# Will this change to a Trainium2 kernel pass its check?

The kernel runs 3 model parts in a row (vith, minicpm2, bitnet) on the 8 cores of one Trainium2 chip. It is written with Tile and Bass and kept as a source tree under src/, which a build step joins into one file. The check builds it, runs it in the instruction-level simulator with the race detector on, and compares the outputs with a reference. The source before the change passes.

## The change

~~~diff
--- a/src/bitnet/plan.py
+++ b/src/bitnet/plan.py
@@ -16,13 +16,13 @@
     Load("b_wu", "bitnet_w_up", "(p k) n -> p k n"),
 ]
 def plan(a):
-    a.buf("b_kn", (P, PAIRS // 4, 4, c.HD), BF16, "v_qkv", "v_ffnB")
+    a.buf("b_kn", (P, PAIRS // 4, 4, c.HD), BF16, "v_qkv", "m_ffnA2")
     a.buf("b_kT", (P, PAIRS, PAST), BF16, "v_out", "b_attn")
     a.buf("b_vn", (PAST, PAIRS, c.HD), BF16, "m_qkvB", "b_attn")
     a.buf("b_wqkv", (P, c.TILES, Q_OWN + 2 * KV_OWN), BF16, "m_qkvA", "b_qkv")
-    a.buf("b_wo", (P, c.TILES, Q_OWN), BF16, "m_ffnB", "b_out")
+    a.buf("b_wo", (P, c.TILES, Q_OWN), BF16, "m_ffnA", "b_out")
     a.buf("b_wg", (P, c.TILES, FF_OWN), BF16, "m_ffnB", "b_ffn")
-    a.buf("b_wu", (P, c.TILES, FF_OWN), BF16, "b_out", "b_ffn", over="v_hidden")
+    a.buf("b_wu", (P, c.TILES, FF_OWN), BF16, "b_attn", "b_ffn")
     a.buf("b_wd", (c.FF_P, CORES, c.FF_TILES, Q_OWN), BF16, "b_attn", "end")
     a.buf("b_rope", (P, P), BF16, "start", "b_attn")
     a.buf("b_gm", (c.T, Q_OWN), BF16, "start", "b_out")
--- a/src/common/down.py
+++ b/src/common/down.py
@@ -7,10 +7,9 @@
 def hidden(k, cfg, g, f):
     last = f == cfg.FF_TILES - 1
     return k.buf(f"{cfg.name}_last{g.name}")[:] if last else k.buf(f"{cfg.name}_hid{g.name}")[:, f, :]
-def partial(k, cfg, g, w, w_tile, part):
-    nc, tokens, hid = k.nc, g.tokens, [hidden(k, cfg, g, f) for f in range(cfg.FF_TILES)]
-    tiles = (*(k.buf(f"{cfg.name}_{n}{g.name}") for n in ("hid", "last")), w_tile, part)
-    for a in range(0, cfg.TILES, PAIR):
+def partial(k, name, moving, w, buffers, part):
+    nc, (rows, tokens), n = k.nc, moving[0].shape, part.shape[2]
+    for a in range(0, n, PAIR):
         bank, acc = k.banks.whole("mm", (P, PAIR, tokens))
         out = part[:, :, a : a + PAIR, :].rearrange("p s m t -> p m s t")
         moved = acc.rearrange("p m (s t) -> p m s t", s=CORES)
@@ -18,14 +17,18 @@
             groups = []
             for m in range(PAIR):
                 cols = slice((a + m) * P, (a + m + 1) * P)
-                groups.append((acc[:, m, :], [(w[: cfg.FF_P, f, cols], hid[f]) for f in range(cfg.FF_TILES)]))
+                groups.append((acc[:, m, :], [(w[:rows, i, cols], x) for i, x in enumerate(moving)]))
             if not a:
                 return accumulate_last(nc, groups)
             return [accumulate(nc, *g) for g in groups][-1]
         def move(on_dve):
             return nc.vector.tensor_copy(out, moved) if on_dve else nc.scalar.copy(out, moved)
-        k.pipeline.step("down", (bank, *tiles), fill, move)
+        k.pipeline.step(name, (bank, *buffers, part), fill, move)
         yield
+def project(k, cfg, g, w, w_tile, part):
+    moving = [hidden(k, cfg, g, f) for f in range(cfg.FF_TILES)]
+    buffers = [k.buf(f"{cfg.name}_{n}{g.name}") for n in ("hid", "last")]
+    yield from partial(k, "down", moving, w, (*buffers, w_tile), part)
 def folded(k, recv):
     tiles, mine = recv.shape[2], recv.shape[3]
     acc = k.bank("ac", (P, tiles, mine))
--- a/src/common/softmax.py
+++ b/src/common/softmax.py
@@ -21,7 +21,7 @@
         k.nc.tensor.transpose(ps[:, b, :], it.p[:, b * P : (b + 1) * P], k.buf("ident")[:])
     it.pT = k.scratch((P, 4, P), BF16, "pT", 2)
     k.copy(it.pT[:, : it.blocks, :], ps)
-def attend(k, cfg, chunks, blocks_of, scores, values, out_of, done):
+def attend(k, cfg, chunks, blocks_of, scores, values, out_of, done=lambda t: None):
     heads = cfg.HEADS
     items = [Item(t, h, blocks_of(t)) for t in chunks for h in range(heads)]
     rows = {t: Rows(k, cfg, out_of(t)) for t in chunks}
--- a/src/minicpm2/attention.py
+++ b/src/minicpm2/attention.py
@@ -1,6 +1,5 @@
 from src.common import softmax
-from src.common.dims import CORES, P
-from src.common.exchange import box, scatter_mix
+from src.common.dims import P
 from src.minicpm2.config import C as c
 def query(k, h):
     rows = slice(c.HD, P) if h == 1 else slice(0, c.HD)
@@ -15,9 +14,5 @@
         nc.tensor.matmul(ps[:, here], lhsT=k.buf("ident")[:], rhs=k.buf("causal")[:], start=False, stop=True)
     def out_of(t):
         return mix[:, t - g.first, :].rearrange("p (h e) -> p h e", h=c.HEADS)
-    def done(t):
-        if t == g.range[-1]:
-            out = box(k, f"{g.name}1", CORES, c.COLS)[: g.mine]
-            scatter_mix(k, out, mix[:])
-    yield from softmax.attend(k, c, g.range, lambda t: t + 1, scores, lambda it, b: k.buf("m_v")[:, b, :], out_of, done)
+    yield from softmax.attend(k, c, g.range, lambda t: t + 1, scores, lambda it, b: k.buf("m_v")[:, b, :], out_of)
 
--- a/src/minicpm2/config.py
+++ b/src/minicpm2/config.py
@@ -3,4 +3,5 @@
 TURNED = 32
 Q, K = C.COLS, C.HD
 IN_TILES = 10
+MIX_P, MIX_TILES = 96, Q // 96
 
--- a/src/minicpm2/ffn.py
+++ b/src/minicpm2/ffn.py
@@ -26,7 +26,7 @@
         yield
 def run(k, g):
     yield from up(k, g)
-    yield from down.partial(k, c, g, k.buf("m_wdown"), k.buf("m_wdown"), k.buf("m_part"))
+    yield from down.project(k, c, g, k.buf("m_wdown"), k.buf("m_wdown"), k.buf("m_part"))
 def send(k, g):
     scatter_tiles(k, arrived(k, g), k.buf("m_part")[:])
 def arrived(k, g):
--- a/src/minicpm2/out_proj.py
+++ b/src/minicpm2/out_proj.py
@@ -1,10 +1,27 @@
-from src.common import norms, residual, vectors
-from src.common.dims import CORES
-from src.common.exchange import box, tiles
+from src.common import down, norms, vectors
+from src.common.dims import BF16, CORES, OWN, P
+from src.common.exchange import box, scatter_tiles, tiles
+from src.common.residual import add_scaled
 from src.minicpm2.config import C as c
+from src.minicpm2.config import MIX_P, MIX_TILES
+def turn(k, g):
+    mix, out = k.buf(f"m_mix{g.name}"), k.buf(f"m_mixT{g.name}")
+    ps = k.bank("tr", (MIX_P, MIX_TILES, g.tokens), BF16)
+    for t in range(g.chunks):
+        for i in range(MIX_TILES):
+            k.nc.tensor.transpose(ps[:, i, t * P : (t + 1) * P], mix[:, t, i * MIX_P : (i + 1) * MIX_P], k.buf("ident")[:])
+    for i in range(MIX_TILES):
+        by_owner = out[:, i, :].rearrange("p (r t j) -> p t r j", r=CORES, j=OWN)
+        k.copy(by_owner, ps[:, i, :].rearrange("p (t r j) -> p t r j", r=CORES, j=OWN))
 def project(k, g):
-    mix = box(k, f"{g.name}1", c.D)[: g.mine]
-    yield from residual.project(k, c, mix, [k.buf("m_wo0"), k.buf("m_wo1")], k.buf(f"m_mixT{g.name}"), k.buf(f"m_x{g.name}")[:], k.buf(f"m_x1{g.name}")[:])
+    turn(k, g)
+    yield
+    mixT, w, part = k.buf(f"m_mixT{g.name}"), k.buf("m_wo"), k.buf("m_sum")
+    yield from down.partial(k, "out", [mixT[:, i, :] for i in range(MIX_TILES)], w, (mixT, w), part)
+    scatter_tiles(k, box(k, f"{g.name}1", CORES, c.TILES, g.mine), part[:])
+def finish(k, g):
+    acc = down.folded(k, box(k, f"{g.name}1", CORES, c.TILES, g.mine))
+    add_scaled(k, k.buf(f"m_x1{g.name}")[:], acc, c.Y_SCALE, k.buf(f"m_x{g.name}")[:])
 def normalize(k, g):
     x1, h2 = k.buf(f"m_x1{g.name}")[:], k.buf(f"m_h2{g.name}")[:]
     k.nc.vector.tensor_mul(h2, x1, norms.over_tokens(vectors.cols(k, "minicpm2_g_m"), g.mine))
--- a/src/minicpm2/plan.py
+++ b/src/minicpm2/plan.py
@@ -3,16 +3,17 @@
 from src.common.groups import GROUPS
 from src.common.stream import Load
 from src.minicpm2.config import C as c
-from src.minicpm2.config import K, Q, TURNED
+from src.minicpm2.config import K, MIX_P, MIX_TILES, Q, TURNED
 ALL = ("core_a", "core_b", "hbm")
 SHARDS = {f"minicpm2_{n}": (None, ALL) for n in ("w_q", "w_k", "w_v", "w_gate", "w_up")}
-SHARDS["minicpm2_w_down"] = (ALL, None)
+SHARDS |= {f"minicpm2_{n}": (ALL, None) for n in ("w_o", "w_down")}
 VECTORS = [("minicpm2_g_a", c.TILES, P), ("minicpm2_g_m", c.TILES, P)]
 LOADS = [
     Load("m_wqkv", "minicpm2_w_q", cols=(0, Q)),
     Load("m_wqkv", "minicpm2_w_k", cols=(Q, Q + K)),
     Load("m_wqkv", "minicpm2_w_v", cols=(Q + K, Q + 2 * K)),
 ]
+OUT_LOADS = [Load("m_wo", "minicpm2_w_o", p=MIX_P)]
 DOWN_LOADS = [Load("m_wdown", "minicpm2_w_down", p=c.FF_P)]
 PHASES = {"A": ("v_ffnB", "m_qkvA", "m_qkvB", "m_ffnA", "m_ffnB"), "B": ("m_qkvA", "m_qkvB", "m_ffnA2", "b_attn", "b_out")}
 def plan(a):
@@ -21,9 +22,9 @@
     a.buf("m_perm", (P, P), BF16, "start", "m_qkvB")
     a.buf("m_sign", (P, 3), F32, "start", "v_attn")
     a.buf("m_wqkv", (P, c.TILES, Q + 2 * K), BF16, "v_qkv", "m_qkvB")
-    for half in range(2):
-        a.buf(f"m_wo{half}", (P, c.TILES // 2, c.D), BF16, "v_out", "m_ffnA2")
-    a.buf("m_wgu", (P, 2, c.TILES, c.FF_TILES * c.FF_P), BF16, "m_qkvA", "b_attn", over="v_hidden")
+    a.buf("m_wo", (MIX_P, MIX_TILES, c.D), BF16, "v_qkv", "m_ffnA2")
+    a.buf("m_sum", (P, CORES, c.TILES, GROUPS[0].mine), BF16, "m_qkvB", "m_ffnA2")
+    a.buf("m_wgu", (P, 2, c.TILES, c.FF_TILES * c.FF_P), BF16, "v_out", "b_attn")
     a.buf("m_wdown", (c.FF_P, c.FF_TILES, c.D), BF16, "v_ffnA", "b_out")
     a.buf("m_qA", (P, c.T), BF16, "m_qkvA", "m_qkvB")
     a.buf("m_qB", (c.HD, c.T), BF16, "m_qkvA", "m_qkvB")
@@ -35,16 +36,12 @@
         a.buf(f"m_x{g.name}", (P, c.TILES, n), BF16, arrive, "m_ffnA2")
         a.buf(f"m_h{g.name}", (P, c.TILES, n), BF16, arrive, attn)
         a.buf(f"m_mix{g.name}", (P, g.chunks, c.COLS), BF16, attn, out)
-        a.buf(f"m_mixT{g.name}", (P, c.TILES, n), BF16, out, out)
+        a.buf(f"m_mixT{g.name}", (MIX_P, MIX_TILES, g.tokens), BF16, out, out)
         a.buf(f"m_x1{g.name}", (P, c.TILES, n), F32, out, leave)
         a.buf(f"m_h2{g.name}", (P, c.TILES, n), BF16, out, ffn)
         down.plan(a, c, g, *{"A": ("m_ffnA", "m_ffnA"), "B": ("m_ffnB2", "b_out")}[g.name])
         a.buf(f"m_y{g.name}", (P, c.TILES, n), BF16, leave, "b_ffn")
         a.buf(f"m_rows{g.name}", (n, c.D + (1024 if g is GROUPS[0] else 0)), BF16, leave, "b_ffn")
-def load_out(k, stream, half):
-    tile, n = k.buf(f"m_wo{half}"), c.TILES // 2
-    src = k.ins["minicpm2_w_o"].rearrange("(p k) n -> p k n", p=P)[:, half * n : (half + 1) * n, :]
-    stream.fill(tile, [(tile[:], src)])
 def load_hidden(k, stream):
     tile = k.buf("m_wgu")
     copies = [(tile[:, i], k.ins[n].rearrange("(k p) n -> p k n", p=P)) for i, n in enumerate(("minicpm2_w_gate", "minicpm2_w_up"))]
--- a/src/schedule.py
+++ b/src/schedule.py
@@ -78,33 +78,29 @@
 WINDOWS = [
     900, *[430] * 7,
     *[350] * 3, *[300] * 4,
-    *[350] * 4, *[350] * 5, *[400] * 7,
+    *[400] * 3, *[280] * 4, *[250] * 7,
     500, 400, 400, 400, 700, 700, *[400] * 4, *[400] * 6, 0,
 ]
 def load_later(k, stream):
     issue = lambda loads: lambda: stream.issue(loads)
-    out = lambda half: lambda: m_plan.load_out(k, stream, half)
     hidden, values, down = (lambda f=f: f(k, stream) for f in (m_plan.load_hidden, b_cache.load_values, b_plan.load_down))
-    first, b = (out(0), out(1), hidden, issue(m_plan.DOWN_LOADS)), b_plan.LOADS
+    first, b = (hidden, issue(m_plan.DOWN_LOADS)), b_plan.LOADS
     stream.later(WINDOWS, *first, issue(b[:3]), values, issue(b[3:4]), issue(b[4:5]), issue(b[5:]), down)
 def vith_middle(k, stream):
     b_cache.load_keys(k, stream)
-    stream.issue(m_plan.LOADS)
+    stream.issue(m_plan.LOADS + m_plan.OUT_LOADS)
     load_later(k, stream)
-    run(v_attention.run(k))
+    run(weave(v_attention.run(k), *spread(v_ffn.fold_bias(k), 1)))
     stream.window()
     run(v_out_proj.project(k, A))
     run(weave(v_out_proj.normalize(k, A), *spread(v_out_proj.project(k, B), 1)))
     k.keys = b_cache.turn_keys(k)
-    fill = chain(call(v_ffn.fold_bias, k), limit(k.keys, 5))
-    run(weave(v_out_proj.normalize(k, B), *spread(fill, 1, times=3, count=2)))
-    keep_warm(k, 2)
+    run(weave(v_out_proj.normalize(k, B), *spread(limit(k.keys, 5), 1, times=3, count=2)))
 def vith_to_minicpm2(k, stream):
     scale = m_qkv.scale_weights(k)
     run(weave(v_ffn.run(k, A), *spread(stream.windows(7), 2), *spread(scale, 1, times=6, count=2)))
     first = chain(call(v_handover.finish, k, A), m_norm_in.run(k, A))
     run(weave(v_ffn.run(k, B), (5, first, 2), (6, first, 1), (7, first, 0)))
-    run(k.keys)
     run(weave(m_qkv.heads(k, A), *spread(stream.windows(3), 3)))
     v_handover.finish(k, B)
     second = m_norm_in.run(k, B)
@@ -112,16 +108,20 @@
     loads = stream.windows(4)
     run(weave(m_attention.run(k, A), (1, second, 1), (2, second, 0), *spread(loads, 4)))
 def minicpm2(k, stream):
-    project, norms = m_out_proj.project(k, A), m_out_proj.normalize(k, A)
-    project = weave(project, *spread(stream.windows(4), 1))
-    run(weave(m_qkv.heads(k, B), (2, chain(project, limit(norms, 1)), 0), (3, norms, 1), (4, norms, 0)))
-    ffn = m_ffn.run(k, A)
-    run(weave(m_attention.run(k, B), *spread(ffn, 3), *spread(stream.windows(5), 4)))
+    run(m_out_proj.project(k, A))
+    heads = weave(m_qkv.heads(k, B), *spread(stream.windows(3), 2))
+    run(limit(heads, 4))
+    norms, ffn = m_out_proj.normalize(k, A), m_ffn.run(k, A)
+    m_out_proj.finish(k, A)
+    run(limit(norms, 1), weave(heads, (1, norms, 0)))
+    run(weave(m_attention.run(k, B), *spread(ffn, 3), *spread(stream.windows(4), 5)))
+    run(limit(ffn, 2), m_out_proj.project(k, B))
     run(weave(ffn, *spread(stream.windows(7), 1)))
     m_ffn.send(k, A)
-    run(m_out_proj.project(k, B))
+    m_out_proj.finish(k, B)
     rows = chain(*(v_handover.turn_rows(k, g) for g in (A, B)))
     run(weave(m_out_proj.normalize(k, B), *spread(rows, 1, times=2, count=2)))
+    run(k.keys)
     run(b_norm_in.run(k))
 def minicpm2_to_bitnet(k, stream):
     ffn = m_ffn.run(k, B)
--- a/src/vith/ffn.py
+++ b/src/vith/ffn.py
@@ -12,6 +12,7 @@
     acc = k.bank("st", (P, n))
     for f in range(n):
         accumulate(nc, acc[:, f : f + 1], [(w[:, i, f * P : (f + 1) * P], b[:, i : i + 1]) for i in range(c.TILES)])
+        yield
     nc.vector.tensor_add(k.buf("v_bup")[:], acc, vectors.cols(k, "vith_b_up"))
 def up(k, g):
     nc, h = k.nc, box(k, f"{g.name}0", CORES, c.TILES, g.mine)
@@ -29,6 +30,6 @@
 def run(k, g):
     part = k.buf("v_part")
     yield from up(k, g)
-    yield from down.partial(k, c, g, plan.w_down(k), k.buf("v_hidden"), part)
+    yield from down.project(k, c, g, plan.w_down(k), k.buf("v_hidden"), part)
     scatter_tiles(k, box(k, f"{g.name}1", CORES, c.TILES, g.mine), part[:])
 
~~~

## Review

The change moves minicpm2's output projection from a gathered mix to partial sums scattered by owner, and shifts several buffer lifetimes and schedule slots. The files of src/ are listed first, to see where memory placement and streams are likely defined.

~~~text
$ wc -l src/*
    1 src/NAME
   89 src/bitnet/attention.py
   21 src/bitnet/cache.py
   13 src/bitnet/config.py
   46 src/bitnet/ffn.py
   31 src/bitnet/norm_in.py
   41 src/bitnet/out_proj.py
   51 src/bitnet/plan.py
   29 src/bitnet/qkv.py
   22 src/bitnet/rope.py
  206 src/build.py
   68 src/common/arena.py
   31 src/common/banks.py
   20 src/common/consts.py
   14 src/common/dims.py
   33 src/common/down.py
   73 src/common/exchange.py
   28 src/common/groups.py
   19 src/common/kernel.py
   19 src/common/layer.py
   24 src/common/matmul.py
   57 src/common/norms.py
    3 src/common/order.py
   10 src/common/output.py
   14 src/common/pipeline.py
   21 src/common/residual.py
   26 src/common/root.py
   63 src/common/softmax.py
   84 src/common/stream.py
   20 src/common/transpose.py
   32 src/common/vectors.py
   29 src/common/weave.py
   30 src/main.py
   22 src/minicpm2/attention.py
    5 src/minicpm2/config.py
   33 src/minicpm2/ffn.py
   13 src/minicpm2/handover.py
    9 src/minicpm2/norm_in.py
   12 src/minicpm2/out_proj.py
   51 src/minicpm2/plan.py
   41 src/minicpm2/qkv.py
   40 src/minicpm2/rope.py
  160 src/schedule.py
   23 src/vith/attention.py
    2 src/vith/config.py
   33 src/vith/ffn.py
   18 src/vith/handover.py
   60 src/vith/norm_in.py
   15 src/vith/out_proj.py
   60 src/vith/plan.py
   28 src/vith/qkv.py
 1893 total
~~~

The list names src/common/arena.py, 68 lines, as the likely place where buffer memory is assigned. How does the arena place buffers?

~~~text
$ cat -n src/common/arena.py | sed -n '1,68p'
1	import random
2	from dataclasses import dataclass
3	from src.common.dims import P, size
4	LIMIT = 184 * 1024
5	GRAIN = 64
6	ORDERS = 600
7	@dataclass
8	class Buffer:
9	    name: str
10	    shape: tuple
11	    dtype: object
12	    first: int
13	    last: int
14	    over: str = ""
15	    offset: int = -1
16	    held: int = -1
17	    @property
18	    def bytes(self):
19	        n = size(self.dtype)
20	        for d in self.shape[1:]:
21	            n *= d
22	        return -(-n // GRAIN) * GRAIN
23	    def meets(self, other):
24	        return self.first <= max(other.last, other.held) and other.first <= max(self.last, self.held)
25	def fit(order):
26	    done, offsets = [], {}
27	    for b in order:
28	        at = 0
29	        for o in sorted((o for o in done if o.meets(b)), key=lambda o: offsets[o.name]):
30	            if offsets[o.name] - at >= b.bytes:
31	                break
32	            at = max(at, offsets[o.name] + o.bytes)
33	        offsets[b.name] = at
34	        done.append(b)
35	    return offsets
36	class Arena:
37	    def __init__(self, stages):
38	        self.at = {s: i for i, s in enumerate(stages)}
39	        self.buffers, self.tiles, self.pool = {}, {}, None
40	    def buf(self, name, shape, dtype, first, last, over=""):
41	        assert name not in self.buffers and shape[0] <= P, name
42	        b = self.buffers[name] = Buffer(name, tuple(shape), dtype, self.at[first], self.at[last], over)
43	        if over:
44	            base = self.buffers[over]
45	            assert max(base.last, base.held) < b.first and b.bytes <= base.bytes, name
46	            base.held = b.last
47	    def solve(self):
48	        rng, best = random.Random(1), None
49	        for n in range(ORDERS):
50	            noise = {b.name: 1 + (0.6 * rng.random() if n else 0) for b in self.buffers.values()}
51	            order = sorted((b for b in self.buffers.values() if not b.over), key=lambda b: (-b.bytes * noise[b.name], b.first, b.name))
52	            offsets = fit(order)
53	            peak = max(offsets[b.name] + b.bytes for b in order)
54	            if best is None or peak < best[0]:
55	                best = (peak, offsets)
56	            if peak <= LIMIT:
57	                break
58	        self.peak = best[0]
59	        assert self.peak <= LIMIT, f"SBUF plan needs {self.peak} bytes"
60	        for b in self.buffers.values():
61	            b.offset = best[1][b.over or b.name]
62	    def open(self, pool):
63	        self.pool = pool
64	    def tile(self, name):
65	        if name not in self.tiles:
66	            b = self.buffers[name]
67	            self.tiles[name] = self.pool.tile(list(b.shape), b.dtype, name=name, tag=name, offset=b.offset)
68	        return self.tiles[name]
~~~

Arena lines 23 to 35 place buffers by their bytes and stage intervals; tile reuse ordering was not shown there. The file list also names src/schedule.py, 160 lines, which the change edits most. Which phases are there?

~~~text
$ cat -n src/schedule.py | sed -n '1,80p'
1	from src.bitnet import attention as b_attention
2	from src.bitnet import cache as b_cache
3	from src.bitnet import ffn as b_ffn
4	from src.bitnet import norm_in as b_norm_in
5	from src.bitnet import out_proj as b_out_proj
6	from src.bitnet import plan as b_plan
7	from src.bitnet import qkv as b_qkv
8	from src.bitnet import rope as b_rope
9	from src.common import consts, vectors
10	from src.common.exchange import Wire
11	from src.common.groups import A, B
12	from src.common.matmul import keep_warm
13	from src.common.order import gpsimd_behind
14	from src.common.pipeline import Pipeline
15	from src.common.stream import Stream
16	from src.common.weave import call, chain, limit, run, spread, weave
17	from src.minicpm2 import attention as m_attention
18	from src.minicpm2 import ffn as m_ffn
19	from src.minicpm2 import handover as m_handover
20	from src.minicpm2 import norm_in as m_norm_in
21	from src.minicpm2 import out_proj as m_out_proj
22	from src.minicpm2 import plan as m_plan
23	from src.minicpm2 import qkv as m_qkv
24	from src.minicpm2 import rope as m_rope
25	from src.minicpm2.config import C as M
26	from src.vith import attention as v_attention
27	from src.vith import ffn as v_ffn
28	from src.vith import handover as v_handover
29	from src.vith import norm_in as v_norm_in
30	from src.vith import out_proj as v_out_proj
31	from src.vith import plan as v_plan
32	from src.vith import qkv as v_qkv
33	from src.vith.config import C as V
34	PHASES = [
35	    "start", "v_qkv", "v_attn", "v_out", "v_ffnA", "v_ffnB",
36	    "m_qkvA", "m_qkvB", "m_ffnA", "m_ffnA2", "m_ffnB", "m_ffnB2", "b_qkv", "b_attn", "b_out", "b_ffn", "end",
37	]
38	DRAM = {"y0": (V.T, V.D), "y1": (M.T, M.D)}
39	SENDS = 25
40	def program(k, stack):
41	    stream, k.pipeline = Stream(k), Pipeline(k)
42	    vith_start(k, stream)
43	    k.wire = Wire(k, stack, SENDS, DRAM)
44	    vith_middle(k, stream)
45	    vith_to_minicpm2(k, stream)
46	    minicpm2(k, stream)
47	    minicpm2_to_bitnet(k, stream)
48	    bitnet(k, stream)
49	def vith_start(k, stream):
50	    pid = k.nc.gpsimd.partition_id()
51	    v_norm_in.load(k)
52	    v_norm_in.load_gains(k)
53	    stream.issue(v_plan.QKV_LOADS)
54	    v_norm_in.load_bias(k)
55	    vectors.load(k)
56	    m_rope.load(k)
57	    b_rope.load(k)
58	    b_out_proj.load_gain(k)
59	    stream.issue(v_plan.LOADS)
60	    v_plan.load_hidden(k, stream)
61	    consts.make(k)
62	    v_norm_in.load_own_rows(k, pid)
63	    stats = [v_norm_in.statistics(k, t) for t in A.range]
64	    for t, (low, r) in zip(A.range, stats):
65	        v_norm_in.apply(k, t, low, r)
66	    stats = [v_norm_in.statistics(k, t) for t in B.range[:1]]
67	    keep_warm(k, 12)
68	    v_norm_in.prepare(k)
69	    run(v_norm_in.turn(k, A, 1))
70	    stats += [v_norm_in.statistics(k, t) for t in B.range[1:]]
71	    for t, (low, r) in zip(B.range, stats):
72	        v_norm_in.apply(k, t, low, r)
73	    vectors.turn(k)
74	    v_qkv.prepare(k)
75	    run(weave(v_qkv.run(k, A), *spread(v_norm_in.turn(k, B, 0), 3, count=3)))
76	    small = chain(*(call(v_norm_in.turn_own_rows, k, g) for g in (A, B)), m_rope.make(k), call(b_rope.make, k))
77	    run(weave(v_qkv.run(k, B), *spread(small, 2)))
78	WINDOWS = [
79	    900, *[430] * 7,
80	    *[350] * 3, *[300] * 4,
~~~

The second half of src/schedule.py holds the woven minicpm2 and bitnet parts that the change reorders. What is the order of the old steps around the output projection and the keys?

~~~text
$ cat -n src/schedule.py | sed -n '81,160p'
81	    *[350] * 4, *[350] * 5, *[400] * 7,
82	    500, 400, 400, 400, 700, 700, *[400] * 4, *[400] * 6, 0,
83	]
84	def load_later(k, stream):
85	    issue = lambda loads: lambda: stream.issue(loads)
86	    out = lambda half: lambda: m_plan.load_out(k, stream, half)
87	    hidden, values, down = (lambda f=f: f(k, stream) for f in (m_plan.load_hidden, b_cache.load_values, b_plan.load_down))
88	    first, b = (out(0), out(1), hidden, issue(m_plan.DOWN_LOADS)), b_plan.LOADS
89	    stream.later(WINDOWS, *first, issue(b[:3]), values, issue(b[3:4]), issue(b[4:5]), issue(b[5:]), down)
90	def vith_middle(k, stream):
91	    b_cache.load_keys(k, stream)
92	    stream.issue(m_plan.LOADS)
93	    load_later(k, stream)
94	    run(v_attention.run(k))
95	    stream.window()
96	    run(v_out_proj.project(k, A))
97	    run(weave(v_out_proj.normalize(k, A), *spread(v_out_proj.project(k, B), 1)))
98	    k.keys = b_cache.turn_keys(k)
99	    fill = chain(call(v_ffn.fold_bias, k), limit(k.keys, 5))
100	    run(weave(v_out_proj.normalize(k, B), *spread(fill, 1, times=3, count=2)))
101	    keep_warm(k, 2)
102	def vith_to_minicpm2(k, stream):
103	    scale = m_qkv.scale_weights(k)
104	    run(weave(v_ffn.run(k, A), *spread(stream.windows(7), 2), *spread(scale, 1, times=6, count=2)))
105	    first = chain(call(v_handover.finish, k, A), m_norm_in.run(k, A))
106	    run(weave(v_ffn.run(k, B), (5, first, 2), (6, first, 1), (7, first, 0)))
107	    run(k.keys)
108	    run(weave(m_qkv.heads(k, A), *spread(stream.windows(3), 3)))
109	    v_handover.finish(k, B)
110	    second = m_norm_in.run(k, B)
111	    run(limit(second, 1))
112	    loads = stream.windows(4)
113	    run(weave(m_attention.run(k, A), (1, second, 1), (2, second, 0), *spread(loads, 4)))
114	def minicpm2(k, stream):
115	    project, norms = m_out_proj.project(k, A), m_out_proj.normalize(k, A)
116	    project = weave(project, *spread(stream.windows(4), 1))
117	    run(weave(m_qkv.heads(k, B), (2, chain(project, limit(norms, 1)), 0), (3, norms, 1), (4, norms, 0)))
118	    ffn = m_ffn.run(k, A)
119	    run(weave(m_attention.run(k, B), *spread(ffn, 3), *spread(stream.windows(5), 4)))
120	    run(weave(ffn, *spread(stream.windows(7), 1)))
121	    m_ffn.send(k, A)
122	    run(m_out_proj.project(k, B))
123	    rows = chain(*(v_handover.turn_rows(k, g) for g in (A, B)))
124	    run(weave(m_out_proj.normalize(k, B), *spread(rows, 1, times=2, count=2)))
125	    run(b_norm_in.run(k))
126	def minicpm2_to_bitnet(k, stream):
127	    ffn = m_ffn.run(k, B)
128	    run(m_handover.turn_rows(k, A))
129	    b_norm_in.send_rows(k)
130	    v_handover.send_rows(k)
131	    run(b_qkv.scale_weights(k), limit(ffn, 1), stream.windows(1))
132	    b_norm_in.in_order(k)
133	    b_qkv.run(k)
134	    b_qkv.send(k)
135	    run(weave(limit(ffn, 3), *spread(stream.windows(3), 1)))
136	    b_attention.turn_heads(k)
137	    gpsimd_behind(k, k.buf("b_cols")[:, 0, :])
138	    m_handover.send_rows(k, A)
139	    run(weave(b_attention.attend(k), *spread(stream.windows(2), 1)))
140	    b_attention.send(k)
141	    v_handover.store(k)
142	    m_handover.store(k, A)
143	    run(weave(limit(ffn, 4), *spread(stream.windows(4), 1)))
144	    b_out_proj.project(k)
145	    b_out_proj.send(k)
146	    run(weave(ffn, *spread(stream.windows(6), 1)))
147	    m_ffn.send(k, B)
148	def bitnet(k, stream):
149	    b_out_proj.turn(k)
150	    run(stream.windows(1))
151	    b_out_proj.inverse_rms(k)
152	    b_ffn.up(k)
153	    b_ffn.send(k)
154	    m_handover.finish(k, B)
155	    run(m_handover.turn_rows(k, B))
156	    m_handover.send_rows(k, B)
157	    keep_warm(k, 8)
158	    b_ffn.down(k)
159	    m_handover.store(k, B)
160	    b_ffn.output(k, k.outs[2])
~~~

How does src/common/stream.py cut loads into windows, which queues carry them, and what does each window wait for?

~~~text
$ cat -n src/common/stream.py | sed -n '1,80p'
1	from dataclasses import dataclass
2	from src.common.dims import P, size
3	RING = 8
4	FULL = (RING, 512 * 1024)
5	WINDOW = (6, 160 * 1024)
6	@dataclass
7	class Load:
8	    buf: str
9	    src: str
10	    layout: str = "(k p) n -> p k n"
11	    p: int = P
12	    cols: tuple = ()
13	class Stream:
14	    def __init__(self, k):
15	        self.k, self.n, self.at = k, 0, 0
16	        self.depth, self.piece = FULL
17	        self.sems = [k.tc.alloc_semaphore(f"stream{i}") for i in range(RING)]
18	        self.gate, self.open = k.tc.alloc_semaphore("gate"), 0
19	        self.todo, self.sizes, self.left = [], None, 0
20	    def later(self, kbs, *loads):
21	        self.depth, self.piece = WINDOW
22	        self.todo, self.sizes, self.next = list(loads), [kb * 1024 for kb in kbs], 0
23	        self.left = self.sizes[0]
24	    def window(self, n=1):
25	        for _ in range(n):
26	            with self.k.tc.tile_critical(name=f"window{self.open}", done={}):
27	                self.k.nc.tensor.nop().then_inc(self.gate, 1)
28	            self.open += 1
29	        while self.todo and self.next < self.open:
30	            self.todo.pop(0)()
31	    def windows(self, times):
32	        for _ in range(times):
33	            self.window()
34	            yield
35	    def fill(self, tile, copies):
36	        pieces = [(self._window_of(d), d, s) for dst, src in copies for d, s in split(dst, src, self.piece)]
37	        sync, self.n, opened = self.k.nc.sync, self.n + 1, 0
38	        sems = [self.sems[(self.at + i) % self.depth] for i in range(min(self.depth, len(pieces)))]
39	        self.at += len(pieces)
40	        done = {(s, 16 * len(range(j, len(pieces), self.depth))): [tile[:]] for j, s in enumerate(sems)}
41	        with self.k.tc.tile_critical(name=f"load{self.n}", done=done):
42	            for i, (window, dst, src) in enumerate(pieces):
43	                sem, turn = sems[i % self.depth], i // self.depth
44	                if turn:
45	                    sync.wait_ge(sem, 16 * turn)
46	                if window > opened:
47	                    sync.wait_ge(self.gate, window)
48	                    opened = window
49	                sync.dma_start(out=dst, in_=src).then_inc(sem, 16)
50	    def _window_of(self, dst):
51	        if self.sizes is None:
52	            return 0
53	        while self.left <= 0 and self.next + 1 < len(self.sizes):
54	            self.next += 1
55	            self.left += self.sizes[self.next]
56	        self.left -= total(dst)
57	        return self.next + 1
58	    def issue(self, loads):
59	        for buf in dict.fromkeys(load.buf for load in loads):
60	            tile, copies = self.k.buf(buf), []
61	            for load in (x for x in loads if x.buf == buf):
62	                src = self.k.ins[load.src].rearrange(load.layout, p=load.p)
63	                a, b = load.cols or (0, src.shape[2])
64	                copies.append((tile[: load.p, :, a:b], src))
65	            self.fill(tile, copies)
66	def total(v):
67	    n = size(v.dtype)
68	    for d in v.shape:
69	        n *= d
70	    return n
71	def split(dst, src, most):
72	    k, n = dst.shape[1], -(-total(dst) // most)
73	    step = max(1, k // n)
74	    whole = [(dst[:, i : min(i + step, k)], src[:, i : min(i + step, k)]) for i in range(0, k, step)]
75	    parts = -(-n // k)
76	    if parts == 1 or len(dst.shape) != 3:
77	        return whole
78	    wide = -(-dst.shape[2] // parts)
79	    return [(d[:, :, a : a + wide], s[:, :, a : a + wide]) for d, s in whole for a in range(0, dst.shape[2], wide)]
80	def burst(k, name, tile, copies, engine):
~~~

Arena stages decide placement, and Stream.window increments one gate from the tensor queue at line 27. Which values does each config.py, dims.py or groups.py give for tokens, own rows, heads and head width?

~~~text
$ grep -rnE '^(C|P|T|CORES|OWN|CHUNKS|WORLD|CHUNK|GROUPS|A|B|TURNED|Q|IN_TILES|PAIRS|PAST|Q_OWN|FF_OWN|KV_OWN)[ ,].*=|self\.(tokens|mine|first|chunks|range)|def (tokens|mine|range|chunks|first)|return .*(CORES|OWN|chunks)' src
src/minicpm2/config.py:2:C = Layer("minicpm2", T=512, D=1536, HEADS=3, HD=64, FF_P=120, FF_TILES=4, EPS=1e-6, SCALE=0.125, Y_SCALE=0.194)
src/minicpm2/config.py:3:TURNED = 32
src/minicpm2/config.py:4:Q, K = C.COLS, C.HD
src/minicpm2/config.py:5:IN_TILES = 10
src/minicpm2/ffn.py:33:    return box(k, "A1", CORES, c.TILES, g.mine)
src/minicpm2/qkv.py:16:    return in_order(box(k, f"{g.name}0", CORES, n, g.mine), m % n, g)
src/common/output.py:6:        return lambda rank: every[t * P + rank * OWN : t * P + (rank + 1) * OWN, :]
src/common/arena.py:24:        return self.first <= max(other.last, other.held) and other.first <= max(self.last, self.held)
src/common/groups.py:9:    def tokens(self):
src/common/groups.py:10:        return self.chunks * P
src/common/groups.py:12:    def mine(self):
src/common/groups.py:13:        return self.chunks * OWN
src/common/groups.py:16:        return slice(self.first * P, self.first * P + self.tokens)
src/common/groups.py:18:    def range(self):
src/common/groups.py:19:        return range(self.first, self.first + self.chunks)
src/common/groups.py:20:A, B = Group("A", 0, 2), Group("B", 2, 2)
src/common/groups.py:21:GROUPS = (A, B)
src/common/groups.py:25:    return gathered[:, :, i, :].rearrange("p r (t j) -> p t r j", t=g.chunks)
src/common/dims.py:2:P = 128
src/common/dims.py:3:CORES = 8
src/common/dims.py:4:WORLD = [list(range(CORES))]
src/common/dims.py:10:CHUNKS = 4
src/common/dims.py:11:OWN = 16
src/vith/config.py:2:C = Layer("vith", T=512, D=1280, HEADS=2, HD=80, FF_P=128, FF_TILES=5, EPS=1e-6, SCALE=0.111803399)
src/bitnet/config.py:3:C = Layer("bitnet", T=96, D=2560, HEADS=20, HD=128, FF_P=128, FF_TILES=4, EPS=1e-6, SCALE=0.088388348)
src/bitnet/config.py:4:IN_TILES = 12
src/bitnet/config.py:8:PAST = 128
src/bitnet/config.py:9:PAIRS = SEQ * KV
src/bitnet/config.py:10:Q_OWN, KV_OWN = C.D // CORES, KV * C.HD // CORES
src/bitnet/config.py:11:FF_OWN = 3456 // CORES
src/bitnet/ffn.py:9:    return [(f * c.FF_P, min(c.FF_P, FF_OWN - f * c.FF_P)) for f in range(c.FF_TILES)]
~~~

Hazards to settle: late k.keys reads of b_kn under a new tenant, and load windows against stages. What are the bitnet buffers and their stages?

~~~text
$ cat -n src/bitnet/plan.py | sed -n '1,51p'
1	from src.bitnet.config import C as c
2	from src.bitnet.config import FF_LAST, FF_OWN, IN_TILES, KV, KV_OWN, PAIRS, PAST, Q_OWN, SEQ
3	from src.common.dims import BF16, CORES, F32, OWN, P
4	from src.common.stream import Load
5	ALL = ("core_a", "core_b", "hbm")
6	SHARDS = {f"bitnet_{n}": (None, ALL) for n in ("w_q", "w_k", "w_v", "w_o", "w_gate", "w_up", "w_down")}
7	SHARDS |= {f"bitnet_{n}": (ALL, None, None, None) for n in ("k_past", "v_past")}
8	SHARDS["bitnet_g_m"] = (ALL,)
9	VECTORS = [("bitnet_g_a", c.TILES, P)]
10	LOADS = [
11	    Load("b_wqkv", "bitnet_w_q", cols=(0, Q_OWN)),
12	    Load("b_wqkv", "bitnet_w_k", cols=(Q_OWN, Q_OWN + KV_OWN)),
13	    Load("b_wqkv", "bitnet_w_v", cols=(Q_OWN + KV_OWN, Q_OWN + 2 * KV_OWN)),
14	    Load("b_wo", "bitnet_w_o"),
15	    Load("b_wg", "bitnet_w_gate", "(p k) n -> p k n"),
16	    Load("b_wu", "bitnet_w_up", "(p k) n -> p k n"),
17	]
18	def plan(a):
19	    a.buf("b_kn", (P, PAIRS // 4, 4, c.HD), BF16, "v_qkv", "v_ffnB")
20	    a.buf("b_kT", (P, PAIRS, PAST), BF16, "v_out", "b_attn")
21	    a.buf("b_vn", (PAST, PAIRS, c.HD), BF16, "m_qkvB", "b_attn")
22	    a.buf("b_wqkv", (P, c.TILES, Q_OWN + 2 * KV_OWN), BF16, "m_qkvA", "b_qkv")
23	    a.buf("b_wo", (P, c.TILES, Q_OWN), BF16, "m_ffnB", "b_out")
24	    a.buf("b_wg", (P, c.TILES, FF_OWN), BF16, "m_ffnB", "b_ffn")
25	    a.buf("b_wu", (P, c.TILES, FF_OWN), BF16, "b_out", "b_ffn", over="v_hidden")
26	    a.buf("b_wd", (c.FF_P, CORES, c.FF_TILES, Q_OWN), BF16, "b_attn", "end")
27	    a.buf("b_rope", (P, P), BF16, "start", "b_attn")
28	    a.buf("b_gm", (c.T, Q_OWN), BF16, "start", "b_out")
29	    a.buf("b_rms", (P, c.T), F32, "b_out", "b_ffn")
30	    a.buf("b_rms_diag", (c.T, c.T), F32, "b_out", "b_ffn")
31	    a.buf("b_cs_row", (2, P), BF16, "start", "v_attn")
32	    a.buf("b_cs", (P, 2), F32, "start", "v_attn")
33	    a.buf("b_h", (P, IN_TILES, OWN), BF16, "m_ffnB", "b_qkv")
34	    a.buf("b_hT", (P, IN_TILES, c.T), BF16, "m_ffnB", "b_qkv")
35	    a.buf("b_qkv", (c.T, Q_OWN + 2 * KV_OWN), BF16, "m_ffnB", "b_attn")
36	    a.buf("b_cols", (P, c.HEADS + 2 * KV, SEQ), BF16, "b_attn", "b_attn")
37	    a.buf("b_turned", (P, c.HEADS + KV, SEQ), BF16, "b_attn", "b_attn")
38	    a.buf("b_mix", (P, c.HEADS, SEQ), BF16, "b_attn", "b_out")
39	    a.buf("b_mixT", (P, c.HEADS, c.T), BF16, "b_out", "b_out")
40	    a.buf("b_x1", (c.T, Q_OWN), F32, "b_out", "end")
41	    a.buf("b_x1h", (c.T, Q_OWN), BF16, "b_out", "b_ffn")
42	    a.buf("b_ssq", (c.T, 1), F32, "b_out", "b_ffn")
43	    a.buf("b_h2T", (P, c.TILES, c.T), BF16, "b_out", "b_ffn")
44	    a.buf("b_hid", (c.FF_P, c.FF_TILES, c.T), BF16, "b_ffn", "end")
45	    a.buf("b_y2", (c.T, Q_OWN), BF16, "end", "end")
46	def load_down(k, stream):
47	    tile, full = k.buf("b_wd"), c.FF_P * (c.FF_TILES - 1)
48	    rows = k.ins["bitnet_w_down"].rearrange("(r l) n -> r l n", r=CORES)
49	    copies = [(tile[:, :, f, :], rows[:, f * c.FF_P : (f + 1) * c.FF_P, :].rearrange("r p n -> p r n")) for f in range(c.FF_TILES - 1)]
50	    copies.append((tile[:FF_LAST, :, c.FF_TILES - 1, :], rows[:, full:, :].rearrange("r p n -> p r n")))
51	    stream.fill(tile, copies)
~~~

What does turn_keys read and write, and how do load_keys and load_values fill their tiles in src/bitnet/cache.py?

~~~text
$ cat -n src/bitnet/cache.py | sed -n '1,21p'
1	from src.bitnet.config import PAIRS, PAST
2	from src.common.dims import BF16, P
3	RUN = 4
4	PART = PAST // RUN
5	def load_keys(k, stream):
6	    tile = k.buf("b_kn")
7	    src = k.ins["bitnet_k_past"].rearrange("b h s e -> (b h s) e").rearrange("(g p i) e -> p g i e", p=P, i=RUN)
8	    stream.fill(tile, [(tile[:], src)])
9	def load_values(k, stream):
10	    tile = k.buf("b_vn")
11	    src = k.ins["bitnet_v_past"].rearrange("b h (c i) e -> i c (b h) e", i=RUN)
12	    stream.fill(tile, [(tile[i * PART : (i + 1) * PART, :, :], src[i]) for i in range(RUN)])
13	def turn_keys(k):
14	    kn, kT = k.buf("b_kn"), k.buf("b_kT")
15	    for g in range(PAIRS // RUN):
16	        ps = k.bank("sc", (P, RUN, P), BF16)
17	        for i in range(RUN):
18	            k.nc.tensor.transpose(ps[:, i, :], kn[:, g, i, :], k.buf("ident")[:])
19	        out = kT[:, g * RUN : (g + 1) * RUN, :].rearrange("e a (i c) -> e i a c", i=RUN)
20	        k.copy(out, ps.rearrange("e i (a c) -> e i a c", a=RUN))
21	        yield
~~~

m_qkvB is the last stage of m_qA and m_qB, and the change starts b_wo at m_ffnA. What are SEQ, KV and PAIRS, hence the byte size of b_vn?

~~~text
$ cat -n src/bitnet/config.py | sed -n '1,13p'
1	from src.common.dims import CORES
2	from src.common.layer import Layer
3	C = Layer("bitnet", T=96, D=2560, HEADS=20, HD=128, FF_P=128, FF_TILES=4, EPS=1e-6, SCALE=0.088388348)
4	IN_TILES = 12
5	KV = 5
6	GROUP = C.HEADS // KV
7	SEQ = C.T // CORES
8	PAST = 128
9	PAIRS = SEQ * KV
10	Q_OWN, KV_OWN = C.D // CORES, KV * C.HD // CORES
11	FF_OWN = 3456 // CORES
12	FF_LAST = FF_OWN - 3 * C.FF_P
13	SENDERS = C.T // 16
~~~

Windows opened before m_ffn.send(A) sum to 1+7+3+4+3+4+7=29; the b_wo load ends at 2880+1440+2400+1920+1600=10240 KB, its last 160 KB piece starts at 10080, inside window index 28 (9980 to 10230). Index 28 is below 29, so b_wg's fill is called, in written order, before finish(B) and the keys; its first piece starts at 10240 KB, in index 29, and so waits for gate 30, which opens after them. What does a tile pool do with overlapping offsets?

~~~text
$ grep -rnE 'overlap|released|stale|offset=' docs
(library or docs, not printed)
~~~

The search pointed to docs/trainium-docs/programming-models/02-tile.md lines 48 to 50, where tiles with offsets may overlap and a first write waits for tiles written earlier. finish(B) adds the scaled sum to m_xB. Which operands does add_scaled read in src/common/residual.py?

~~~text
$ grep -rnE . src/common/residual.py
1:from src.common import transpose
2:from src.common.dims import ALU, P
3:from src.common.matmul import accumulate
4:STEP = 3
5:def project(k, cfg, mix, weights, mixT, x, out):
6:    n_in = mix.shape[1] // P
7:    transpose.to_columns(k, mixT, mix, n_in, strided=True)
8:    yield
9:    w = [b[:, i, :] for b in weights for i in range(n_in // len(weights))]
10:    acc = k.bank("mm", (P, cfg.TILES, mix.shape[0]))
11:    for m in range(cfg.TILES):
12:        cols = slice(m * P, (m + 1) * P)
13:        accumulate(k.nc, acc[:, m, :], [(w[i][:, cols], mixT[:, i, :]) for i in range(n_in)])
14:        if m % STEP == STEP - 1:
15:            yield
16:    add_scaled(k, out, acc, cfg.Y_SCALE, x)
17:def add_scaled(k, out, y, scale, x):
18:    if scale == 1.0:
19:        k.nc.vector.tensor_add(out, y, x)
20:    else:
21:        k.nc.vector.scalar_tensor_tensor(out, y, scale, x, ALU.mult, ALU.add)
~~~

02-tile.md line 48 says Tile makes a first write wait for the last use of the tiles on its bytes; residual.py line 21 reads x, so finish(B) reads m_xB. What does 02-tile.md say of manual_schedule and of an older tile used after the newer tile's first write in program order?

~~~text
$ grep -rnE 'manual_schedule|program order|last use|[Dd]eadlock|slot|later use|old tile|older tile' docs/trainium-docs/programming-models/02-tile.md
(library or docs, not printed)
~~~

02-tile.md line 206 says of the written order in a manual_schedule region that the compile stops when an instruction needs a pool slot which nothing but a later instruction on its own engine frees, and line 48 keeps the wait for the last use. It showed no rule against a read later in program order. Left open by the lines read: norms.py, the send's wait on m_sum, and the full arena list. Does the changed kernel pass?

## Verdict

1. The change scatters partial output sums through m_sum instead of gathering mix rows, moves key turning later and retimes loads.
2. Load order: b_vn's last piece starts at 8480 KB, the end of index 21, so it lies in index 22, and b_wo's fill is called only at the first window opened after the 22 opened by the end of attention B. m_qkvB tenants are then finished.
3. Weightiest risk: b_wg's fill is called once window 29 is open, before finish(B) and the keys read m_ffnA2 tenants in written order, though its pieces wait for gate 30; m_xB likely lies in its bytes. 02-tile.md line 48 makes that write wait for their last use.
4. Stream fills issue on sync (stream.py line 37), while add_scaled runs on vector and key transposes on tensor, so line 206's same-engine cycle likely does not arise.
5. Open: norms.py scratch, arena peak (likely fits) and the send's release of m_sum, which likely works as for m_part. These weigh too little against a pass.

Forecast: passes.

## The check

~~~text
tile_stack_vith_minicpm2_bitnet.py: 49 modules, 1751 lines
Relative error of output 0 in the simulator: 3.502e-03
Relative error of output 1 in the simulator: 3.964e-03
Relative error of output 2 in the simulator: 6.576e-03
1 passed
~~~

## What the pass rests on

The check passed, with relative errors 3.502e-03, 3.964e-03 and 6.576e-03. Left to test is the choice of box: project(B) scatters before m_ffn.send(A), and finish(B) folds after it. Does keeping the second output projection in B1 matter, if m_ffn.send(A) uses A1?

The output projection of group B arrives in box B1, while the feed-forward partials of group A arrive in box A1. schedule.py runs project(B), then m_ffn.send(A), then finish(B), so the separate box keeps the two sets of partials apart. With both in A1, each core can write its slice of a peer's A1 a second time before that peer has folded the first data. Nothing read so far orders the peer's fold ahead of that write, and finish(B) comes after it in the written order.

~~~diff
--- a/src/minicpm2/out_proj.py
+++ b/src/minicpm2/out_proj.py
@@ -18,9 +18,9 @@
     yield
     mixT, w, part = k.buf(f"m_mixT{g.name}"), k.buf("m_wo"), k.buf("m_sum")
     yield from down.partial(k, "out", [mixT[:, i, :] for i in range(MIX_TILES)], w, (mixT, w), part)
-    scatter_tiles(k, box(k, f"{g.name}1", CORES, c.TILES, g.mine), part[:])
+    scatter_tiles(k, box(k, "A1", CORES, c.TILES, g.mine), part[:])
 def finish(k, g):
-    acc = down.folded(k, box(k, f"{g.name}1", CORES, c.TILES, g.mine))
+    acc = down.folded(k, box(k, "A1", CORES, c.TILES, g.mine))
     add_scaled(k, k.buf(f"m_x1{g.name}")[:], acc, c.Y_SCALE, k.buf(f"m_x{g.name}")[:])
 def normalize(k, g):
     x1, h2 = k.buf(f"m_x1{g.name}")[:], k.buf(f"m_h2{g.name}")[:]
~~~

The kernel likely builds. The run likely stops with a RaceCondition between two remote writes into box_A1; if the detector sees them as ordered, output 1 has wrong values, since finish(B) folds feed-forward partials.

~~~text
tile_stack_vith_minicpm2_bitnet.py: 49 modules, 1751 lines
E   concourse.bass_interp.WorkerRaceCondition: Worker process crashed during simulation: 1 (exit code 1), 2 (exit code 1), 3 (exit code 1), 4 (exit code 1), 5 (exit code 1), 6 (exit code 1), 7 (exit code 1), 8 (exit code 1)
E   Worker 1 raised bass_rust.RaceCondition: Multi-core race on box_A1_650: prior op issued by core 5, current op issued by core 5 (detected on core 0)
E   WRITE(box_A1_650) without proper synchronization with prior op WRITE(box_A1_650) that updates collective_10_88 to 10, but this WRITE only waited on collective_10_88 >= 0.
E   Prior Instruction I-2631 :  PL RemoteDMABroadcastHostgenTriggerAnt wait:S[DMAHOSTGEN0_88]>=64 out=[dt.bfloat16@box_A1_650_set:[[3840, 128], [1, 3072]]] in=[dt.bfloat16@m_sum_1993_set:[[3072, 128], [1, 3072]]] contiguous_bytes=768 remote_sem=133 remote_sem_name=collective_10_88 local_sem_update=SyncUpdate(sync_type='semaphore', id=165, ant_name='DMAHOSTGEN0_88', update_mode='sem-add-imm', update_value=16, update_reg=None) src_stride_d=768 src_stride_i=262144 src_stride_j=0 dst_stride_s=768 dst_stride_i=262144 dst_stride_j=0 dim_i=128 dim_j=1 dst_shared=False cce=0 cce_dtype=0 replica_group_size=8 port_peer_only=False  layer=timed_kernel
E   Current Instruction I-2732 :  PL RemoteDMABroadcastHostgenTriggerAnt wait:S[DMAHOSTGEN0_88]>=80 out=[dt.bfloat16@box_A1_650_set:[[3840, 128], [1, 3072]]] in=[dt.bfloat16@m_part_2466_set:[[3072, 128], [1, 3072]]] contiguous_bytes=768 remote_sem=134 remote_sem_name=collective_11_88 local_sem_update=SyncUpdate(sync_type='semaphore', id=166, ant_name='DMAHOSTGEN1_88', update_mode='sem-add-imm', update_value=16, update_reg=None) src_stride_d=768 src_stride_i=262144 src_stride_j=0 dst_stride_s=768 dst_stride_i=262144 dst_stride_j=0 dim_i=128 dim_j=1 dst_shared=False cce=0 cce_dtype=0 replica_group_size=8 port_peer_only=False  layer=timed_kernel
E   Prior WRITE AP: PhysicalAccessPattern(ap=[[3840, 128], [1, 384]], offset=1920, dtype=dt.bfloat16, dynamic_ap_info=None, memref='box_A1_650', memsetref='box_A1_650_set', shape_register=None, bass_ap=None)
E   Current WRITE AP: PhysicalAccessPattern(ap=[[3840, 128], [1, 384]], offset=1920, dtype=dt.bfloat16, dynamic_ap_info=None, memref='box_A1_650', memsetref='box_A1_650_set', shape_register=None, bass_ap=None)
E   Shadow view of prior WRITE:1233
E   Shadow view of current WRITE:1233
E   Prior Instruction Traceback:
E     File "test_sim_stack_vith_minicpm2_bitnet.py", line 1161, in test_tile_stack_vith_minicpm2_bitnet
E       _rtest()
E     File "test_sim_stack_vith_minicpm2_bitnet.py", line 867, in test_tile_stack_vith_minicpm2_bitnet
E       _ret = tile_stack_vith_minicpm2_bitnet_kernel(tc, ins, outs)
E     File "src/main.py:30, in tile_stack_vith_minicpm2_bitnet_kernel
E       schedule__program(common_kernel__Kernel(tc, ins, outs, arena, banks, small), stack)
E     File "src/schedule.py:46, in schedule__program
E       schedule__minicpm2(k, stream)
E     File "src/schedule.py:118, in schedule__minicpm2
E       common_weave__run(common_weave__limit(ffn, 2), minicpm2_out_proj__project(k, common_groups__B))
E     File "src/common/weave.py:3, in common_weave__run
E       for _ in s:
E     File "src/minicpm2/out_proj.py:21, in minicpm2_out_proj__project
E       common_exchange__scatter_tiles(k, common_exchange__box(k, "A1", common_dims__CORES, minicpm2_config__C.TILES, g.mine), part[:])
E     File "src/common/exchange.py:71, in common_exchange__scatter_tiles
E       k.wire.send(common_exchange__scatter(flat(out), flat(src), "R p S f -> S p R f"))
E     File "src/common/exchange.py:41, in send
E       self.finish(self.begin(*moves))
E     File "src/common/exchange.py:36, in begin
E       return self._add((self.take(), 0, []), moves)
E     File "src/common/exchange.py:45, in _add
E       total += self.cc.remote_dma_broadcast_einops(m.out, m.src, remote_sem=sem, **m.how)
E     File "concourse/tile.py", line 989, in remote_dma_broadcast_einops
E     File "concourse/bass.py", line 830, in remote_dma_broadcast_einops
E   Current Instruction Traceback:
E     File "test_sim_stack_vith_minicpm2_bitnet.py", line 1161, in test_tile_stack_vith_minicpm2_bitnet
E       _rtest()
E     File "test_sim_stack_vith_minicpm2_bitnet.py", line 867, in test_tile_stack_vith_minicpm2_bitnet
...
E       trigger = self.tc.nc.gpsimd.remote_dma_broadcast_einops(
E     File "concourse/bass.py", line 830, in remote_dma_broadcast_einops
E   (The other workers' errors are in this exception's `raised`, and on stderr.)
1 failed
~~~

## Why

In the changed kernel, src/minicpm2/out_proj.py scatters group B's partial sums from m_sum into box_B1; m_ffn.send(A) then scatters m_part into box_A1, before finish(B) folds the first set. With both in box_A1 the run stopped with a RaceCondition: on core 0, core 5's write from m_part met its own earlier write from m_sum. The earlier write updates collective_10_88 to 10, and the later one had waited on it only for >= 0. That bears out the separate box; the runs do not isolate the load windows, the later key turning or the placement of b_wg. In these runs group B's output-projection exchange, sent before m_ffn.send(A) and read after it, held in box_B1 and raced in box_A1; the source before the change also used box_B1 for its exchange of group B's mix.

Read before the verdict: src/common/arena.py:1-68, src/schedule.py:1-80, src/schedule.py:81-160, src/common/stream.py:1-80, src/bitnet/plan.py:1-51, src/bitnet/cache.py:1-21, src/bitnet/config.py:1-13.
